# Will this change to a Trainium2 kernel pass its check?

The kernel runs 3 model parts in a row (pythia, gemma, granited) on the 8 cores of one Trainium2 chip. It is written with Tile and Bass and kept as a source tree under src/, which a build step joins into one file. The check builds it, runs it in the instruction-level simulator with the race detector on, and compares the outputs with a reference. The source before the change passes.

## The change

~~~diff
--- a/src/common/plan.py
+++ b/src/common/plan.py
@@ -67,7 +67,7 @@
     },
     "gemma": {
         "xT": (0, 1, 6), "k": (2,), "v": (3,), "rot": (7,), "q": (4, 5), "scores": (6,), "probs": (1,), "mix": (7,),
-        "gain": (2,), "warm": (4, 5, 5, 5), "row": (1,), "y": (2, 3), "mean_y": (0,), "mean_x": (6,), "x1T": (0, 7),
+        "gain": (2,), "warm": (3, 4, 5, 5, 5), "row": (1,), "y": (2, 3), "mean_y": (0,), "mean_x": (6,), "x1T": (0, 7),
         "r2": (6,), "unit": (4, 5, 2, 3), "unit_relay": (2, 3, 4, 5, 0, 1), "down": (6, 7), "mean_z": (0,),
     },
     "granited": {"s": (6,), "kt": (5, 0), "mm": (1, 2, 3), "small": (4,)},
--- a/src/gemma/down.py
+++ b/src/gemma/down.py
@@ -10,7 +10,12 @@
 ORDER = [(r, g, j) for some in (range(6), (6, 7)) for g in range(NG) for r in some for j in range(3)]
 def product(k, t):
     z = k.bank("down", [P, COLS])
-    accumulate(k.nc, z[:], [(k.hid[t, g][:, r, j, :], k.w_down[9 * r + 3 * g + j]) for r, g, j in ORDER])
+    pairs = [(k.hid[t, g][:, r, j, :], k.w_down[9 * r + 3 * g + j]) for r, g, j in ORDER]
+    first = len(ORDER) // 3 if t > 1 else len(ORDER)
+    accumulate(k.nc, z[:], pairs[:first], last=first == len(ORDER))
+    if t > 1:
+        finish(k, t - 2)
+        accumulate(k.nc, z[:], pairs[first:], first=False)
     my_share(k, t, "z", z[:])
     k.last_part = times(k.nc, k.zg[t % 2][:], z[:], k.g_m2[:])
 def finish(k, t):
@@ -32,11 +37,10 @@
     for t in range(NT):
         product(k, t)
         share(k, t, "z")
-        if t:
-            finish(k, t - 1)
-        else:
+        if t == 0:
             k.ex_hid.settle()
         yield
+    finish(k, NT - 2)
 def finish_last(k):
     finish(k, NT - 1)
 
--- a/src/gemma/heads.py
+++ b/src/gemma/heads.py
@@ -1,7 +1,7 @@
 from src.common.base import ACTF, P
 from src.common.exchange import open_block
 from src.common.handover import own_columns
-from src.common.matmul import accumulate, transposed
+from src.common.matmul import accumulate, keep_warm, transposed
 from src.common.order import run
 from src.common.softmax import exp_rows, masked_shift, scale_rows
 from src.gemma.config import CAP, COLS, NT, SCORE
@@ -17,6 +17,8 @@
     for g, engine in enumerate(("dve", "act", "dve")):
         transpose_x(k, 0, (g,), engine)
     input_stats(k, 0)
+def warm_up(k):
+    keep_warm(k, k.consts.ident, 20, P)
 def first_pair(k):
     for g, engine in enumerate(("dve", "act", "dve")):
         transpose_x(k, 1, (g,), engine)
--- a/src/schedule.py
+++ b/src/schedule.py
@@ -4,7 +4,7 @@
 from src.gemma import plan as gemma_plan
 from src.gemma.down import down, finish_last, next_rows, store_tile
 from src.gemma.gate_up import later_groups
-from src.gemma.heads import attention, first_pair, first_tile, k_and_v, open_kv, second_pair
+from src.gemma.heads import attention, first_pair, first_tile, k_and_v, open_kv, second_pair, warm_up
 from src.gemma.middle import first_group, output_projections
 from src.granited import loads as granited_loads
 from src.granited import plan as granited_plan
@@ -39,6 +39,7 @@
     k.loads.advance()
     open_kv(k)
     first_tile(k)
+    warm_up(k)
     run(parts)
     first_pair(k)
     k.loads.advance()
@@ -66,9 +67,9 @@
     run(tiles, 1)
     run(steps)
     k.loads.advance(g.last_part)
-    store_tile(g, 1)
     run(tiles)
     k.loads.advance(g.last_part)
+    store_tile(g, 1)
     take_input(k, next_rows(g))
     k.behind_send[0, "mix"] = [lambda: finish_last(g)]
     k.behind_send[0, "x"], k.behind_send[1, "mix"] = [lambda: store_tile(g, 2)], [lambda: store_tile(g, 3)]
~~~

## Review

The change moves finish of tile t-2 into the middle of product, adds a warm_up after first_tile, and moves store_tile(g, 1). What do the lines of src/gemma/down.py show about the buffers zg in product, share and finish?

~~~text
$ cat -n src/gemma/down.py | sed -n '1,70p'
1	from src.common.base import F32, P
2	from src.common.exchange import open_block, row_halves
3	from src.common.handover import store
4	from src.common.matmul import accumulate
5	from src.common.vector import add_scaled, times
6	from src.gemma.config import COLS, D, NG, NT
7	from src.gemma.consts import row_gain
8	from src.gemma.oproj import my_share, scale, share
9	from src.gemma.plan import allocate_down
10	ORDER = [(r, g, j) for some in (range(6), (6, 7)) for g in range(NG) for r in some for j in range(3)]
11	def product(k, t):
12	    z = k.bank("down", [P, COLS])
13	    accumulate(k.nc, z[:], [(k.hid[t, g][:, r, j, :], k.w_down[9 * r + 3 * g + j]) for r, g, j in ORDER])
14	    my_share(k, t, "z", z[:])
15	    k.last_part = times(k.nc, k.zg[t % 2][:], z[:], k.g_m2[:])
16	def finish(k, t):
17	    add_scaled(k.nc, k.out_mine[t][:], k.zg[t % 2][:], scale(k, t, "z"), k.x1[:, t, :])
18	    rows = k.out_rows[t]
19	    if t:
20	        k.ex_out.root(rows, k.out_mine[t][:], lambda rank: rows[:, rank, :])
21	    else:
22	        k.ex_out.all_gather(row_halves(lambda rank, part: rows[part, rank, :], k.out_mine[t]), rows, 32)
23	def store_tile(k, t):
24	    store(k, k.nc.sync, slice(P * t, P * t + P), slice(0, D), k.out_rows[t][:].rearrange("p r c -> p (r c)"))
25	def next_rows(k):
26	    return k.out_rows[0][0:32].rearrange("p r c -> p (r c)")[:, 0:2048]
27	def down(k):
28	    allocate_down(k)
29	    k.map.free("xs")
30	    k.g_m2 = row_gain(k, k.map.tile("xs", "g_m2", [P, COLS], F32), 1)
31	    k.ex_out = open_block(k, "gemma_out", [k.rows["z"], *k.out_rows], 2 * NT, 6)
32	    for t in range(NT):
33	        product(k, t)
34	        share(k, t, "z")
35	        if t:
36	            finish(k, t - 1)
37	        else:
38	            k.ex_hid.settle()
39	        yield
40	def finish_last(k):
41	    finish(k, NT - 1)
~~~

In down.py the old loop ran finish(t-1) after share(t); the new one runs finish(t-2) inside product(t), before times rewrites zg[t % 2], and finish(NT-2) after the last yield. What do my_share, share and scale in src/gemma/oproj.py write and send?

~~~text
$ cat -n src/gemma/oproj.py | sed -n '1,80p'
1	from src.common.base import P
2	from src.common.matmul import accumulating, transposed
3	from src.common.norms import gain, rstd_pow, square_sum
4	from src.common.vector import add_scaled, times
5	from src.gemma.config import COLS, EPS, ROOT_D
6	MEANS = "yxz"
7	def my_share(k, t, n, values):
8	    i = MEANS.index(n)
9	    square_sum(k.nc, values, k.junk[:, 0 : values.shape[1]], ROOT_D, k.tok[t]["mine"][:, i : i + 1])
10	def share(k, t, n):
11	    nc, i = k.nc, MEANS.index(n)
12	    ps = k.bank("row", [1, P])
13	    nc.tensor.matmul(ps[:], k.tok[t]["mine"][:, i : i + 1], k.consts.ident32[:], start=True, stop=True)
14	    row = k.row[n][32 * t : 32 * t + 1, :]
15	    k.last_row = nc.scalar.copy(row, ps[:])
16	    block = k.ex_out if n == "z" else k.ex_mix
17	    block.everyone(k.rows[n][32 * t : 32 * t + 8, :], row, "R p q -> S (R p) q")
18	def output_projection(k, t):
19	    y = k.bank("y", [P, COLS])
20	    yield from accumulating(k.nc, y[:], [(k.mixT[t][:, i // 2, i % 2, :], k.wo[:, i, :]) for i in range(16)], (7,))
21	    my_share(k, t, "y", y[:])
22	    times(k.nc, k.yg[t][:], y[:], k.g_a2[:])
23	def scale(k, t, n):
24	    nc, eight = k.nc, slice(32 * t, 32 * t + 8)
25	    ps = k.bank("mean_" + n, [P, 1])
26	    nc.tensor.matmul(ps[:], k.rows[n][eight, :], k.consts.ones32[eight, 0:1], start=True, stop=True)
27	    r = k.tok[t]["r"][:, 2 * MEANS.index(n) : 2 * MEANS.index(n) + 2]
28	    nc.vector.tensor_scalar_add(r[:, 0:1], ps[:], EPS)
29	    rstd_pow(k, r[:, 1:2], r[:, 0:1])
30	    return r[:, 1:2]
31	def residual(k, t):
32	    r = scale(k, t, "y")
33	    add_scaled(k.nc, k.x1[:, t, :], k.yg[t][:], r, k.xs[:, t, :])
34	    my_share(k, t, "x", k.x1[:, t, :])
35	def mlp_input(k, t):
36	    nc = k.nc
37	    main = k.x1[:, t, 0:256].rearrange("p (m j) -> p j m", j=2)
38	    rest = k.x1[:, t, 256:288].rearrange("p (m j) -> p j m", j=2)
39	    ps = transposed(k, "x1T", [P, 2, P], [main[:, j, :] for j in range(2)])
40	    ps_rest = transposed(k, "x1T", [16, 2, P], [rest[:, j, :] for j in range(2)])
41	    a, b = k.x1T[t]
42	    for j in range(2):
43	        gain(nc, "dve", a[:, j, :], ps[:, j, :], k.gm[:, j : j + 1])
44	    k.ex_h.everyone(k.h_main[t][:].rearrange("p (R j) q -> p R j q", j=2), a[:], "R p j q -> S p R j q")
45	    for j in range(2):
46	        k.last_x1T = nc.vector.tensor_scalar_mul(b[:, j, :], ps_rest[:, j, :], k.gr[:, j : j + 1])
47	    k.ex_h.everyone(k.h_rest[t][:], b[:], "R i j q -> S (R i) j q")
48	def mlp_scale(k, t):
49	    r = scale(k, t, "x")
50	    gain(k.nc, "dve", k.diag[:], k.consts.ident32[:], r)
51	    yield
52	    ps = k.bank("r2", [P, P])
53	    k.nc.tensor.matmul(ps[:], k.consts.ones32[:], k.diag[:], start=True, stop=True)
54	    k.nc.vector.tensor_copy(k.r2[:, t, :], ps[:])
~~~

The diff splits accumulate by last and first arguments. What does src/common/matmul.py do with first and last?

~~~text
$ cat -n src/common/matmul.py | sed -n '1,60p'
1	from src.common.base import BF16, P
2	def accumulate(nc, out, pairs, first=True, last=True, **how):
3	    pairs = list(pairs)
4	    for n, (stationary, moving) in enumerate(pairs):
5	        ins = nc.tensor.matmul(
6	            out, stationary, moving, start=first and n == 0, stop=last and n == len(pairs) - 1, **how
7	        )
8	    return ins
9	def accumulating(nc, out, pairs, pauses=()):
10	    pairs = list(pairs)
11	    for n, (stationary, moving) in enumerate(pairs):
12	        nc.tensor.matmul(out, stationary, moving, start=n == 0, stop=n == len(pairs) - 1)
13	        if n in pauses:
14	            yield
15	def blockwise(nc, out, stationary, moving, first, last):
16	    return nc.tensor.matmul(out, stationary, moving, start=first, stop=last, skip_group_check=True)
17	def transposes(nc, outs, sources, ident):
18	    for out, source in zip(outs, sources, strict=True):
19	        ins = nc.tensor.transpose(out, source, ident)
20	    return ins
21	def transposed(k, use, shape, sources, ident=None):
22	    ps = k.bank(use, shape, BF16)
23	    transposes(k.nc, [ps[:, i, :] for i in range(shape[1])], sources, k.consts.ident[:] if ident is None else ident)
24	    return ps
25	def rows_to_columns(k, ps, rows, square):
26	    for i in range(rows.shape[1]):
27	        k.nc.tensor.matmul(ps[:, i, :], rows[:, i, :], k.consts.ident[square, square], start=True, stop=True)
28	def row_to_all(k, ps, row):
29	    k.nc.tensor.matmul(ps, k.consts.ones_row[:], row, start=True, stop=True)
30	def copy(nc, engine, out, source):
31	    return nc.vector.tensor_copy(out, source) if engine == "dve" else nc.scalar.copy(out, source)
32	def keep_warm(k, zeros, n, cols=512):
33	    ps = k.bank("warm", [P, cols])
34	    for _ in range(n):
35	        k.nc.tensor.matmul(ps[:], zeros[:, 0:P], zeros[:, 0:cols], start=True, stop=True)
~~~

The diff moves store_tile(g, 1). In which order does src/schedule.py run the parts, and what surrounds the moved store and the resumption of the down generator?

~~~text
$ cat -n src/schedule.py | sed -n '1,80p'
1	from src.common.order import run
2	from src.common.relay import Relay
3	from src.gemma import loads as gemma_loads
4	from src.gemma import plan as gemma_plan
5	from src.gemma.down import down, finish_last, next_rows, store_tile
6	from src.gemma.gate_up import later_groups
7	from src.gemma.heads import attention, first_pair, first_tile, k_and_v, open_kv, second_pair
8	from src.gemma.middle import first_group, output_projections
9	from src.granited import loads as granited_loads
10	from src.granited import plan as granited_plan
11	from src.granited.config import LAYERS
12	from src.granited.consts import load_small
13	from src.granited.layers import behind_attention, first_attention, layer, prepare, take_input
14	from src.pythia import loads as pythia_loads
15	from src.pythia import plan as pythia_plan
16	from src.pythia.down import down as pythia_down
17	from src.pythia.head import head
18	from src.pythia.second import second
19	from src.pythia.up import up_beside_attention, up_rest
20	def pythia_stages(program, ins, out):
21	    k = pythia_plan.begin(program, ins, out)
22	    k.loads = pythia_loads.batches(k)
23	    k.loads.advance()
24	    head(k)
25	    second(k)
26	    k.loads.advance()
27	    up_beside_attention(k)
28	    up_rest(k)
29	    return k
30	def pythia_to_gemma(program, p, ins, out):
31	    parts = pythia_down(p)
32	    run(parts, 1)
33	    k = gemma_plan.begin(program, ins, out)
34	    k.loads = gemma_loads.batches(k)
35	    k.loads.advance()
36	    run(parts, 1)
37	    k.x = p.y
38	    gemma_plan.allocate_attention(k)
39	    k.loads.advance()
40	    open_kv(k)
41	    first_tile(k)
42	    run(parts)
43	    first_pair(k)
44	    k.loads.advance()
45	    k_and_v(k)
46	    p.sums.settle()
47	    second_pair(k)
48	    return k
49	def gemma_stages(k):
50	    last = attention(k)
51	    output_projections(k, last)
52	    first_group(k)
53	def gemma_to_granited(program, g, ins, out):
54	    k = granited_plan.begin(program, ins, out)
55	    k.loads, k.keys_relay = granited_loads.batches(k), Relay(k, "keys", ("pe", "dve", "act"))
56	    load_small(k)
57	    later_groups(g)
58	    tiles, steps = down(g), prepare(k)
59	    run(tiles, 1)
60	    k.loads.advance(g.last_part)
61	    run(steps, 1)
62	    run(tiles, 1)
63	    run(steps, 1)
64	    k.loads.advance(g.last_part)
65	    store_tile(g, 0)
66	    run(tiles, 1)
67	    run(steps)
68	    k.loads.advance(g.last_part)
69	    store_tile(g, 1)
70	    run(tiles)
71	    k.loads.advance(g.last_part)
72	    take_input(k, next_rows(g))
73	    k.behind_send[0, "mix"] = [lambda: finish_last(g)]
74	    k.behind_send[0, "x"], k.behind_send[1, "mix"] = [lambda: store_tile(g, 2)], [lambda: store_tile(g, 3)]
75	    behind_attention(k, 0, first_attention(k))
76	    g.ex_out.settle()
77	    return k
78	def schedule(program, ins, outs):
79	    p = pythia_stages(program, ins["pythia"], outs[0])
80	    g = pythia_to_gemma(program, p, ins["gemma"], outs[1])
~~~

Schedule lines 59 to 65 resume tiles twice before store_tile(g, 0), and the diff leaves that store in place while finish(0) moves into product(2). Other hazards are the open accumulation across scale's matmul and the ex_out order. How many steps does run in src/common/order.py take?

~~~text
$ cat -n src/common/order.py | sed -n '1,40p'
1	from concourse import mybir
2	def after(tc, later, earlier, why, sync=False):
3	    kind = mybir.DependencyClass.Sync if sync else mybir.DependencyClass.NoSync
4	    tc.add_manual_dep(later, earlier.ins.name, mybir.DependencyInfo(kind, mybir.DependencyReason.DATA), reason=why)
5	def apart(tc, later, earlier, why):
6	    tc.declare_no_dep(later.ins, earlier.ins.name, reason=why)
7	def run(steps, count=None):
8	    while count is None or count > 0:
9	        try:
10	            next(steps)
11	        except StopIteration:
12	            return
13	        if count is not None:
14	            count -= 1
15	class Weave:
16	    def __init__(self, pieces=()):
17	        self.todo = list(pieces)
18	    def add(self, pieces):
19	        self.todo += pieces
20	    def run(self, n=None):
21	        for _ in range(len(self.todo) if n is None else min(n, len(self.todo))):
22	            self.todo.pop(0)()
~~~

order.py lines 7 to 14 advance one yield per count, so store_tile(g, 0) at schedule.py line 65 follows t=0 and t=1 only, ahead of finish(0) in product(2). matmul.py lines 2 to 8 start and stop the group only at the outer ends. How does src/common/exchange.py order sends, arrivals and reads of a block such as ex_out?

~~~text
$ cat -n src/common/exchange.py | sed -n '1,80p'
1	import concourse.bass as bass
2	from src.common.base import GROUP, N_CORES
3	from src.common.routes import BY_XOR, TO_ROOT, arms, engines, route
4	RING = 59
5	class Exchange:
6	    def __init__(self, tc):
7	        self.tc, self.blocks = tc, []
8	def open_block(k, name, outs, arrivals, lanes, pile=False):
9	    blocks = k.exchange.blocks
10	    blocks.append(Block(k.exchange.tc, name, outs, arrivals, lanes, pile, first=not blocks))
11	    return blocks[-1]
12	class Block:
13	    def __init__(self, tc, name, outs, arrivals, lanes, pile, first):
14	        self.tc, self.pile = tc, pile
15	        n = RING if first else arrivals + lanes
16	        self.block = tc.collective(replica_groups=GROUP, shared_outs=[o[:] for o in outs], sems=n, stream=name)
17	        self.cc = self.block.__enter__()
18	        slots = list(self.cc.sems)[n - arrivals - lanes :]
19	        self.arrivals, self.lanes = slots[:arrivals], slots[arrivals:]
20	        self.unread = []
21	        self.expected = {}
22	    def arrival(self):
23	        sem = self.arrivals.pop(0)
24	        self.expected[id(sem)] = 0
25	        return sem
26	    def landed(self, sem, acquire):
27	        return self.cc.wait_inc(sem, self.expected.pop(id(sem)), acquire=[a[:] for a in acquire])
28	    def turn(self):
29	        self.lanes.append(self.lanes.pop(0))
30	    def _lane(self):
31	        lane = self.lanes[0]
32	        if not self.pile:
33	            self.turn()
34	            while any(u[0] is lane for u in self.unread):
35	                self.settle_oldest()
36	        return lane
37	    def settle_oldest(self):
38	        lane = self.unread[0][0]
39	        mine = [u for u in self.unread if u[0] is lane]
40	        self.unread = [u for u in self.unread if u[0] is not lane]
41	        count = sum(u[1] for u in mine)
42	        sources = [source for u in mine for source in u[2]]
43	        self.cc.wait_inc(lane, count, acquire_for_writing=sources, block_collective=True)
44	    def settle(self, keep=0):
45	        while len(self.unread) > keep:
46	            self.settle_oldest()
47	    def release(self, tile):
48	        while any(source.tensor.name == tile[:].tensor.name for u in self.unread for source in u[2]):
49	            self.settle_oldest()
50	    def _sent(self, lane, count, sources):
51	        if self.block is not None:
52	            self.block.__exit__(None, None, None)
53	            self.block = None
54	        self.unread.append((lane, count, sources))
55	    def broadcast(self, dst, src, to=None, **pattern):
56	        arrived, lane = to or self.arrivals.pop(0), self._lane()
57	        inc = self.cc.remote_dma_broadcast_einops(dst, src, remote_sem=arrived, local_sem=lane, **pattern)
58	        self._sent(lane, self.tc.nc.gpsimd.remote_dma_broadcast_local_sem_inc, [src])
59	        if to is None:
60	            self.cc.wait_inc(arrived, inc, acquire=[dst])
61	        else:
62	            self.expected[id(to)] += inc
63	    def everyone(self, dst, src, pattern):
64	        self.broadcast(dst, src, repeat=pattern)
65	    def direct(self, sends, landing, packets=None):
66	        arrived, lane = self.arrivals.pop(0), self._lane()
67	        due, sent = [], set()
68	        for rank, chip in arms(self.tc):
69	            due = due or arriving(sends, chip)
70	            mine = [(route(chip[rank], chip[to], mask), chip[to], dst, src) for to, mask, dst, src in sends(rank, chip)]
71	            self.cc.remote_dma_fused([transfer(*one, arrived, packets) for one in mine], local_sem=lane)
72	            sent.add(sum(engines(mask) for mask, *_ in mine))
73	            if len(set(due)) > 1 and due[rank]:
74	                self.cc.wait_inc(arrived, due[rank], acquire=[landing[:]])
75	        (count,) = sent
76	        self._sent(lane, count, [src for *_, src in mine])
77	        if len(set(due)) == 1:
78	            self.cc.wait_inc(arrived, due[0], acquire=[landing[:]])
79	    def to_mate(self, dst, src, landing):
80	        self.direct(lambda rank, chip: [(rank ^ 1, None, dst(rank), src(rank))], landing)
~~~

The store goes through store of src/common/handover.py, named in line 3 of down.py. What does that function issue, on which queue, and does it wait for an arrival of its source rows?

~~~text
$ cat -n src/common/handover.py | sed -n '1,60p'
1	import concourse.bass as bass
2	from src.common.base import N_CORES
3	def store(k, queue, rows, cols, tile):
4	    queue.dma_start(out=k.out[rows, cols], in_=tile, cond=k.rank(queue) == 0)
5	def own_columns(k, dst, rows, width):
6	    k.nc.scalar.copy(dst, rows[:, bass.ds(k.rank(k.nc.scalar) * width, width)])
7	def share_tokens(block, rows, mine):
8	    block.everyone(rows, mine, "R a c -> S (R a) c")
~~~

The open accumulation across scale's matmul turns on the banks, listed in the gemma table of src/common/plan.py that the diff touches. What lies in the banks?

~~~text
$ cat -n src/common/plan.py | sed -n '1,80p'
1	SBUF_BYTES = 212480
2	ALIGN = 32
3	def stack(at, **sizes):
4	    out = {}
5	    for name, size in sizes.items():
6	        assert size % ALIGN == 0, (name, size)
7	        out[name] = (at, size)
8	        at += size
9	    assert at <= SBUF_BYTES, (out, at)
10	    return out
11	REGIONS = {
12	    "shared": stack(210688, shared=1792),
13	    "pythia": {
14	        **stack(0, wup=51200, hmT=20480, head=89600),
15	        **stack(161280, att=28960, hid=10240, mix=3072, early=4480, late=2656),
16	        **stack(0, res=10560, part0=5120),
17	        **stack(16384, y=20480),
18	        **stack(64512, part1=5120, spare=4096),
19	        **stack(94720, dn=66560, recv=20480, sum=7680),
20	    },
21	    "gemma": {
22	        **stack(36864, w_qkv=18432, xT0=9216, xT1=9216, wo=9216, wr=9216, w0=24576, qkv=18432, mixT=16384, q=8192),
23	        **stack(184320, low=5920, att=12384),
24	        **stack(0, hid3=18432, hid0=18432, hid2=18432, hid1=18432),
25	        **stack(116736, h2=18432, w1=24576, w2=24576),
26	        **stack(190240, x1T=4096, mlp=8288, tok=928, first=2176, xs=2304, x1=2656),
27	        **stack(135168, down1=8064),
28	        **stack(159744, out=18432),
29	        **stack(82944, mine=5632),
30	    },
31	    "granited": {
32	        **stack(116736, kv_raw=4096, kv=4096, s0=8192, small=2048),
33	        **stack(143360, s1=8192, s2=8192),
34	        **stack(18432, s3=8192, s4=8192),
35	        **stack(55296, s5=8192, s6=8192),
36	        **stack(36864, s7=8192, s8=8192),
37	        **stack(73728, s9=8192),
38	        **stack(92160, s10=8192, s11=8192, s12=8192),
39	        **stack(135168, s13=8192),
40	        **stack(0, act=6144, xm=2048, gain=2048, recv2=3968, xt=1024),
41	        **stack(178176, recv=6144, const=18304),
42	        **stack(184320, gain_rows=4096),
43	        **stack(82944, rows=4096),
44	    },
45	}
46	LIVE = (
47	    "pythia: wup hmT head att hid mix early late",
48	    "pythia: wup hmT dn att hid mix early late",
49	    "pythia: res part0 y part1 spare dn recv sum hid mix late, gemma: w_qkv wo wr first",
50	    "pythia: res part0 y part1 spare recv sum late, gemma: w_qkv first xT0 wo wr w0 qkv mixT q att xs",
51	    "pythia: y, gemma: w_qkv first xT0 xT1 wo wr w0 qkv mixT q low att xs",
52	    "gemma: wo wr w0 h2 mixT low x1T mlp tok first xs x1 w2",
53	    "gemma: hid3 hid0 hid2 hid1 wo wr w0 h2 w1 w2 low x1T mlp tok first xs x1, shared: shared",
54	    "gemma: hid0 hid1 hid2 hid3 wo w0 down1 out mine tok first xs x1, granited: kv_raw kv s0 small s1 s2 const recv",
55	    "gemma: hid1 hid2 hid3 wo w0 down1 out mine tok first xs x1, granited: kv_raw kv s0 small s1 s2 s3 s4 const recv",
56	    "gemma: hid2 hid3 wo w0 down1 out mine tok first xs x1, granited: kv_raw kv s0 small s1 s2 s3 s4 s5 s6 const recv",
57	    "gemma: hid3 wo w0 down1 out mine tok first xs x1,"
58	    "granited: kv_raw kv s0 small s1 s2 s3 s4 s5 s6 s7 s8 const recv",
59	    "gemma: out mine tok first xs x1, granited: kv_raw kv s0 small s1 s2 s3 s4 s5 s6 s7 s8 s9 s10 s11 s12 s13 const"
60	    " recv act xm gain recv2 xt, shared: shared",
61	)
62	BANKS = {
63	    "pythia": {
64	        "warm": (3,), "ga": (6,), "rot": (2,), "norm": (4, 5, 6, 7), "norm3": (6, 7, 6), "qkv": (0, 1, 2, 3, 4, 5),
65	        "qkt": (0, 1, 5, 6), "scores": (2,), "probs": (3,), "values": (7,), "mix": (6,), "bup": (6,),
66	        "up": (4, 5, 0, 1), "down": (0, 1, 2, 3), "sums": (4, 5),
67	    },
68	    "gemma": {
69	        "xT": (0, 1, 6), "k": (2,), "v": (3,), "rot": (7,), "q": (4, 5), "scores": (6,), "probs": (1,), "mix": (7,),
70	        "gain": (2,), "warm": (4, 5, 5, 5), "row": (1,), "y": (2, 3), "mean_y": (0,), "mean_x": (6,), "x1T": (0, 7),
71	        "r2": (6,), "unit": (4, 5, 2, 3), "unit_relay": (2, 3, 4, 5, 0, 1), "down": (6, 7), "mean_z": (0,),
72	    },
73	    "granited": {"s": (6,), "kt": (5, 0), "mm": (1, 2, 3), "small": (4,)},
74	}
75	def check():
76	    for line in LIVE:
77	        used = []
78	        for part in line.split(","):
79	            layer, names = part.strip().split(":")
80	            used += [(*REGIONS[layer][name], f"{layer} {name}") for name in names.split()]
~~~

exchange.py lines 16 to 18 hand the out_rows tiles to the collective as shared outs, and handover.py lines 3 to 4 issue a plain dma_start on rank 0. down.py line 9 takes allocate_down from src/gemma/plan.py. Where are out_rows, out_mine, zg and the row tiles placed?

~~~text
$ cat -n src/gemma/plan.py | sed -n '80,110p'
80	def allocate_down(k):
81	    m = k.map
82	    k.out_rows = m.tiles("out", "out_rows", NT, [P, N_CORES, COLS])
83	    k.out_mine = m.tiles("mine", "out_mine", NT, [P, COLS])
84	    k.zg = m.tiles("mine", "zg", 2, [P, COLS], F32)
85	    k.row["z"], k.rows["z"] = m.tile("mine", "row_z", [P, P], F32), m.tile("mine", "rows_z", [P, P], F32)
~~~

plan.py lines 80 to 85 place out_rows in region out at 159744 and zg, out_mine in region mine. exchange.py line 60 makes the receive wait acquire the destination as part of the broadcast. What do all_gather and root do, and how do they order the arrivals into out_rows?

~~~text
$ cat -n src/common/exchange.py | sed -n '80,140p'
80	        self.direct(lambda rank, chip: [(rank ^ 1, None, dst(rank), src(rank))], landing)
81	    def pair(self, slots, src, landing):
82	        two = lambda rank: ((rank ^ 1, 0x00FF), (rank, 0xFF00))
83	        self.direct(lambda rank, chip: [(to, mask, slots[rank & 1], src) for to, mask in two(rank)], landing)
84	    def root(self, dst, src, slot):
85	        n = src.shape[0] // 8
86	        def sends(rank, chip):
87	            mask = [e for e in range(16) if TO_ROOT[rank // 4] >> e & 1]
88	            return [(0, 1 << e, slot(rank)[n * i : n * i + n], src[n * i : n * i + n]) for i, e in enumerate(mask)]
89	        self.direct(sends, dst, n)
90	    def all_to_all(self, halves, landing, packets):
91	        def sends(rank, chip):
92	            pairs = [(to, BY_XOR[chip[to].pnc ^ chip[rank].pnc]) for to in range(N_CORES)]
93	            return [(to, 1 << e, *half) for to, two in pairs for e, half in zip(two, halves(rank, to))]
94	        self.direct(sends, landing, packets)
95	    def all_gather(self, halves, landing, packets):
96	        self.all_to_all(lambda rank, to: halves(rank), landing, packets)
97	def arriving(sends, chip):
98	    due = [0] * N_CORES
99	    for sender in range(N_CORES):
100	        for to, mask, *_ in sends(sender, chip):
101	            due[to] += engines(route(chip[sender], chip[to], mask))
102	    return due
103	def transfer(mask, to, dst, src, arrived, packets):
104	    there = bass.Dst(dst, rid=to.rid, pnc=to.pnc, write_sem=arrived.sem)
105	    if packets is None:
106	        return bass.RemoteDMATransfer(dma_engine_mask=mask, srcs=[src], dsts=[there])
107	    form = bass.DmaForm("packet", rows=packets)
108	    return bass.RemoteDMATransfer(dma_engine_mask=mask, pieces=[([bass.Src(src)], [there])], forms=[form])
109	def row_halves(place, src):
110	    n = src.shape[0] // 2
111	    return lambda rank: [(place(rank, rows), src[rows]) for rows in (slice(0, n), slice(n, 2 * n))]
~~~

The store at schedule.py line 65 reads out_rows[0] on the sync queue, and schedule.py shows no finish(0) ahead of line 65. Which lines of the libraries raise an error on a read of a tile that lacks a write, or on a stale owner of bytes?

~~~text
$ grep -rnE '[Uu]ninitialized (read|SBUF|PSUM|memory)|uninitialized_read|stale (read|tile|data|owner)|another tensor|read of (an )?un|reads? .*(unwritten|uninit)|[Rr]ead before' lib/concourse
(library or docs, not printed)
~~~

The listing pointed to bass_interp_rust.pyi lines 453 to 465. What does the simulator raise for bytes of another tensor?

~~~text
$ cat -n lib/concourse/bass_interp_rust.pyi | sed -n '448,470p'
(library or docs, not printed)
~~~

The stub lines answer that, with check_uninitialized_reads on (its default), the interpreter's shadow memory raises on a read of bytes that were never written or whose last write went through a different tensor. The store at schedule.py line 65 now precedes finish(0). Does the check of the changed kernel report that early read of out_rows[0], or another fault first?

## Verdict

1. The change delays finish by one tile: finish(0) moves from down step t=1 into product(2). It moves store_tile(g, 1) past run(tiles), but leaves store_tile(g, 0) at schedule.py line 65.
2. order.py lines 7 to 14 take one yield per count. Two resumptions precede line 65, so t=0 and t=1 have run. Before, t=1 ran finish(0), whose all_gather (down.py line 22, exchange.py lines 77 to 78) acquires out_rows[0] before the store. Now that wait follows the store in program order.
3. handover.py line 4 is a bare sync dma_start on rank 0, without a wait of its own.
4. bass_interp_rust.pyi lines 461 to 463: with check_uninitialized_reads on (its default), a read of bytes never written, or written last through a different tensor, raises. This weighs most. Remote arrivals landing first would likely give a race instead; that and a build refusal stay open, as no line read settles them.
5. zg[t % 2]: closed for Vector order, as finish(t-2) precedes times in product(t) in down.py.
6. The open sum: z is in banks 6 and 7, mean_z in bank 0 (plan.py line 71); closed.
7. Lanes: eight sends over six lanes, settled by exchange.py lines 34 to 35.

Forecast: bad read.

## The check

~~~text
tile_stack_pythia_gemma_granited.py: 50 modules, 2488 lines
E   concourse.bass_interp.WorkerFailure: Worker process crashed during simulation: 1 (exit code 1)
E   Worker 1 raised RuntimeError: Attempt to read data for sbuf tensor out_rows0_10513 (id: 399) accessed memory that's potentially conflicting with
E     - w_gate2_9191 (debug: Some(OpDebugInfo(OpDebugInfoData { op_name: None, tensorizer_id: None, filename: Some("tile_stack_pythia_gemma_granited.py"), lineno: Some(133), bass_funcname: Some("common_arena__Map.tile"), kernel_name: Some("test_tile_stack_pythia_gemma_granited:timed_kernel"), 
E    [len(self.mem_ids) = 565]
E   caused by RuntimeError: in instruction I-10797: OpDebugInfo(OpDebugInfoData { op_name: None, tensorizer_id: None, filename: Some("tile_stack_pythia_gemma_granited.py"), lineno: Some(539), bass_funcname: Some("common_handover__store"), kernel_name: Some("test_tile_stack_pythia_gemma_granited:timed_kernel"), 
1 failed
~~~

## Finding the cause

The output answers with a bad read: the store at common_handover__store reads out_rows0 while its bytes are last written through w_gate2. What do the lines of the changed src/schedule.py now show around store_tile(g, 0), and where does the resumption that runs finish(0) end?

~~~text
$ cat -n src/schedule.py | sed -n '54,80p'
54	def gemma_to_granited(program, g, ins, out):
55	    k = granited_plan.begin(program, ins, out)
56	    k.loads, k.keys_relay = granited_loads.batches(k), Relay(k, "keys", ("pe", "dve", "act"))
57	    load_small(k)
58	    later_groups(g)
59	    tiles, steps = down(g), prepare(k)
60	    run(tiles, 1)
61	    k.loads.advance(g.last_part)
62	    run(steps, 1)
63	    run(tiles, 1)
64	    run(steps, 1)
65	    k.loads.advance(g.last_part)
66	    store_tile(g, 0)
67	    run(tiles, 1)
68	    run(steps)
69	    k.loads.advance(g.last_part)
70	    run(tiles)
71	    k.loads.advance(g.last_part)
72	    store_tile(g, 1)
73	    take_input(k, next_rows(g))
74	    k.behind_send[0, "mix"] = [lambda: finish_last(g)]
75	    k.behind_send[0, "x"], k.behind_send[1, "mix"] = [lambda: store_tile(g, 2)], [lambda: store_tile(g, 3)]
76	    behind_attention(k, 0, first_attention(k))
77	    g.ex_out.settle()
78	    return k
79	def schedule(program, ins, outs):
80	    p = pythia_stages(program, ins["pythia"], outs[0])
~~~

The lines show store_tile(g, 0) at line 66 after two resumptions of tiles, while the third resumption at line 67 runs product(2) with finish(0). Does the kernel pass when that store follows the third resumption and the loads at line 69, just where store_tile(g, 1) stood before the change?

The message names out_rows0, read by the dma_start of store in src/common/handover.py line 4, over bytes last written through w_gate2. The store is store_tile(g, 0) at line 66 of src/schedule.py. By then tiles has been resumed twice (lines 60 and 63), which runs t=0 and t=1 of down. The change moved finish(0) from the end of step t=1 into product(2), which runs in the third resumption at line 67. So the store is issued before the all_gather that fills out_rows[0] and before its acquire. The change moved store_tile(g, 1) one step later to match, but left store_tile(g, 0) where it was.

~~~diff
--- a/src/schedule.py
+++ b/src/schedule.py
@@ -63,10 +63,10 @@
     run(tiles, 1)
     run(steps, 1)
     k.loads.advance(g.last_part)
-    store_tile(g, 0)
     run(tiles, 1)
     run(steps)
     k.loads.advance(g.last_part)
+    store_tile(g, 0)
     run(tiles)
     k.loads.advance(g.last_part)
     store_tile(g, 1)
~~~

The read of out_rows0 now follows the all_gather of finish(0), so the message on w_gate2 should go away. The stores of tiles 1 to 3 already follow their finishes in program order. The check likely passes; a further fault from warm_up in bank 3 is less likely.

~~~text
tile_stack_pythia_gemma_granited.py: 50 modules, 2488 lines
Relative error of output 0 in the simulator: 3.905e-03
Relative error of output 1 in the simulator: 6.765e-03
Relative error of output 2 in the simulator: 7.908e-03
1 passed
~~~

The fix was run again with one part left out at a time (lines of the changed kernel):
- src/schedule.py:66: needed; without it: E   concourse.bass_interp.WorkerFailure: Worker process crashed during simulation: 1 (exit code 1)
- src/schedule.py:70: needed; without it: E   AssertionError: relative error 5.230109e-01 > 2e-2 in output 1

## Why

The change moves finish(0) from step t=1 of down in src/gemma/down.py into product(2), which runs at the third resumption of tiles. It moves store_tile(g, 1) in src/schedule.py later as well, but leaves store_tile(g, 0) after the second resumption. That store's dma_start on the sync queue therefore preceded, in program order, the all_gather that fills out_rows[0], and worker 1 stopped on out_rows0, whose bytes potentially conflicted with w_gate2. With store_tile(g, 0) placed after the third resumption, the check passed. With the early store left in, it crashed again; with the later store left out, output 1 had a relative error of 0.523. In these runs, the store of out_rows[0] failed when issued ahead of finish(0) in program order and held when issued after it.

Read before the verdict: src/gemma/down.py:1-70, src/gemma/oproj.py:1-80, src/common/matmul.py:1-60, src/schedule.py:1-80, src/common/order.py:1-40, src/common/exchange.py:1-80, src/common/handover.py:1-60, src/common/plan.py:1-80, src/gemma/plan.py:80-110, src/common/exchange.py:80-140, lib/concourse/bass_interp_rust.pyi:448-470.
